# Will this change to a Trainium2 kernel pass its check?

The kernel runs 3 model parts in a row (vith, stable3, phimoe) on the 8 cores of one Trainium2 chip. It is written with Tile and Bass and kept as a source tree under src/, which a build step joins into one file. The check builds it, runs it in the instruction-level simulator with the race detector on, and compares the outputs with a reference. The source before the change passes.

## The change

~~~diff
--- a/src/common/norm.py
+++ b/src/common/norm.py
@@ -19,7 +19,8 @@
 def shift_of(env, mean, rstd):
     rows, n = rstd.shape
     shift = env.small.tile([rows, n], F32, name=f"bn_shift{n}")
-    env.nc.vector.scalar_tensor_tensor(shift[:], mean, -1.0, rstd, op0=OP.mult, op1=OP.mult)
+    env.nc.gpsimd.tensor_tensor(shift[:], mean, rstd, op=OP.mult)
+    env.nc.gpsimd.tensor_scalar_mul(shift[:], shift[:], -1.0)
     return shift[:]
 def normalize(env, out, x, mean, rstd):
     env.nc.vector.tensor_scalar(out, x, mean, rstd, OP.subtract, OP.mult)
--- a/src/phimoe/expert.py
+++ b/src/phimoe/expert.py
@@ -10,7 +10,7 @@
             last = mm.group(env, ps[:, n, :], [(turn.features(env.h_all[:, i, :], c.KT, first + n), sel[:, i, :]) for i in range(2)])
         for n in range(4):
             k = first + n
-            norm.gain_bias(env, "act" if n % 2 else "dve", hT[:, k, :], ps[:, n, :], env.consts.column("phimoe_g_m", k), env.consts.column("phimoe_b_m", k))
+            norm.gain_bias(env, "act" if first % 8 else "dve", hT[:, k, :], ps[:, n, :], env.consts.column("phimoe_g_m", k), env.consts.column("phimoe_b_m", k))
     return hT, last
 def hidden(env, e, hT, bank, copy=0):
     nc, w = env.nc, env.w_in[e][:].rearrange("p k (j m) -> p k m j", m=c.FT)
--- a/src/schedule.py
+++ b/src/schedule.py
@@ -61,7 +61,7 @@
     oproj.piece(env, c.R, 1)
     oproj.piece(env, c.R, 2)
     h2 = ln2.normalize(env, c.R)
-    warm.pe(env, 20, 7)
+    warm.pe(env, 20, 0)
     up.run(env, c.Z, [lambda: ln2.turned(env, c.R, h2), lambda: ln2.keep(env, c.R)], fold.weight_steps(env),
            lambda last: env.stream.start(moe_load.up(env, 0), after=last))
     lm_hand.open_exchanges(env)
@@ -74,7 +74,7 @@
     for m in range(3):
         sums.finish(m)
     warm.pe(env, 8, 3)
-    lm_hand.run(env, env.y0[c.Z][0:c.Z.own, :], 6)
+    lm_hand.run(env, env.y0[c.Z][0:c.Z.own, :], (6, 7))
     down.run(env, c.R)
     warm.pe(env, 8, 6)
 def stable3(env):
--- a/src/stable3/attn.py
+++ b/src/stable3/attn.py
@@ -57,8 +57,9 @@
         pt = env.bank(bank, [128, 3, 128], BF16, "mixT3")
         for n, (at, width) in enumerate(c.MIX):
             turn.block(env, pt[0:width, n, :], self.rows[:, at:at + width])
-        mm.copy(env, "act", env.mixT3[:, 0:2, self.here], pt[:, 0:2, :])
-        mm.copy(env, "dve", env.mixT3[0:64, 2, self.here], pt[0:64, 2, :])
+        engine = "dve" if self.i % 2 else "act"
+        mm.copy(env, engine, env.mixT3[:, 0:2, self.here], pt[:, 0:2, :])
+        mm.copy(env, engine, env.mixT3[0:64, 2, self.here], pt[0:64, 2, :])
 def units(env, half):
     return [Unit(env, half, pair) for pair in range(c.HEADS // PAIR)]
 
--- a/src/stable3/hand.py
+++ b/src/stable3/hand.py
@@ -8,16 +8,15 @@
     env.zT_all = [env.place("stable3.zT_all", x) for x in range(2)]
     for x in range(2):
         env.moves["zT", x] = Exchange(env, env.zT_all[x])
-def run(env, z, bank):
+def run(env, z, banks):
     mean, rstd = norm.stats_of(env, [[z[:, at:at + width] for at, width in cuts()]], c.EPS)
     zn = env.place("stable3.zn")
     norm.normalize(env, zn[:], z, mean, rstd)
-    pt = env.bank(bank, [128, c.KT, c.OWN], BF16, "zT")
     for x in range(2):
-        zT = env.place("stable3.zT", x)
-        for k in range(N * x, N * x + N):
-            turn.block(env, pt[:, k, :], turn.features(zn, c.KT, k))
-        mm.copy(env, "act" if x else "dve", zT[:], pt[:, N * x:N * x + N, :])
+        zT, pt = env.place("stable3.zT", x), env.bank(banks[x], [128, N, c.OWN], BF16, "zT")
+        for k in range(N):
+            turn.block(env, pt[:, k, :], turn.features(zn, c.KT, N * x + k))
+        mm.copy(env, "act" if x else "dve", zT[:], pt[:])
         env.moves["zT", x].gather(zT, "R p k j -> S p R k j")
 def begin_spread(env):
     env.h3T = [env.place("stable3.hT", i) for i in range(c.TILES)]
--- a/src/vith/attn.py
+++ b/src/vith/attn.py
@@ -48,12 +48,12 @@
         attend.divide(env, rows[:].rearrange("p (h e) -> p h e", h=c.HEADS), ps[:], c.HEADS, c.HD)
     def turn(self, n):
         env, rows = self.env, self.rows[n]
-        pt = env.bank((attend.SCORES[1], attend.SCORES[1] + 1)[n % 2], [128, 2, 128], BF16, "mixT")
-        turn.block(env, pt[:, 0, :], rows[:, 0:128])
-        turn.block(env, pt[0:32, 1, :], rows[:, 128:160])
+        pA, pB = (env.bank(attend.SCORES[1] + x, [128, 128], BF16, "mixT") for x in range(2))
+        turn.block(env, pA[:], rows[:, 0:128])
+        turn.block(env, pB[0:32, :], rows[:, 128:160])
         own = slice(16 * n, 16 * n + 16)
-        mm.copy(env, "act", self.sendA[:, :, own], pt[:, 0, :].rearrange("p (s b) -> p s b", b=16))
-        mm.copy(env, "dve", self.sendB[:, :, own], pt[0:32, 1, :].rearrange("p (s b) -> p s b", b=16))
+        mm.copy(env, "act", self.sendA[:, :, own], pA[:].rearrange("p (s b) -> p s b", b=16))
+        mm.copy(env, "dve", self.sendB[:, :, own], pB[0:32, :].rearrange("p (s b) -> p s b", b=16))
     def send(self):
         self.env.moves[self.g, "mix"].send(("rearrange", self.sendA, "R p S j -> S p R j", {}),
                                            ("rearrange", self.sendB, "R (x b) S j -> S (R b) x j", {"b": 16}))
--- a/src/vith/front.py
+++ b/src/vith/front.py
@@ -1,7 +1,7 @@
 from src.common import mm, norm, turn
 from src.common.env import BF16
 from src.vith import config as c
-TURN, QKV, HEADS = (0, 1, 2), (3, 4), (5, 6)
+TURN, QKV, HEADS = (0, 1, 2, 7), (3, 4), (5, 6)
 class Rows:
     def __init__(self, env, i):
         self.env, self.i = env, i
@@ -16,14 +16,14 @@
             norm.normalize(env, self.xn[:], x[:], self.mean, self.rstd)
 def turn_pair(env, pair):
     cols = slice(pair[0].i * 128, (pair[1].i + 1) * 128)
-    for first in range(0, c.KT, 4):
-        ks = range(first, min(first + 4, c.KT))
-        ps = env.bank(TURN[first // 4], [128, len(ks), 256], BF16, "hT")
+    for first in range(0, c.KT, 8):
+        ks = range(first, min(first + 8, c.KT))
+        ps = [env.bank(TURN[first // 4 + odd], [128, len(ks) // 2, 256], BF16, "hT") for odd in range(2)]
         for n, k in enumerate(ks):
             for x, rows in enumerate(pair):
-                turn.block(env, ps[:, n, x * 128:(x + 1) * 128], turn.features(rows.xn, c.KT, k))
+                turn.block(env, ps[n % 2][:, n // 2, x * 128:(x + 1) * 128], turn.features(rows.xn, c.KT, k))
         for n, k in enumerate(ks):
-            norm.gain_bias(env, "act" if k % 2 else "dve", env.hT[:, k, cols], ps[:, n, :],
+            norm.gain_bias(env, "act" if n % 2 else "dve", env.hT[:, k, cols], ps[n % 2][:, n // 2, :],
                            env.consts.column("vith_g_a", k), env.consts.column("vith_b_a", k))
 def products(env, i):
     nc, ps = env.nc, env.bank(QKV[i % 2], [128, c.QKV], name="qkv")
@@ -31,14 +31,15 @@
     for k in range(c.KT):
         nc.tensor.matmul(ps[:], env.hT[:, k, i * 128:(i + 1) * 128], env.w_qkv[:, :, k, :], start=False, stop=k == c.KT - 1)
     qk = env.place("vith.qk", i % 3)
-    mm.copy(env, "act", qk[:], ps[:, 0:320])
-    mm.copy(env, "dve", env.v[:, i, :, 0:c.HD], ps[:, 320:480].rearrange("p (h e) -> p h e", h=2))
+    engine = "dve" if i % 2 else "act"
+    mm.copy(env, engine, qk[:], ps[:, 0:320])
+    mm.copy(env, engine, env.v[:, i, :, 0:c.HD], ps[:, 320:480].rearrange("p (h e) -> p h e", h=2))
     return qk
 def heads(env, i, qk):
     pt = env.bank(HEADS[i % 2], [c.HD, 4, 128], BF16, "qkT")
     for n in range(4):
         turn.block(env, pt[:, n, :], qk[:, n * c.HD:(n + 1) * c.HD])
-    mm.copy(env, "dve" if i % 2 else "act", env.qkT[0:c.HD, :, i * 128:(i + 1) * 128], pt[:])
+    mm.copy(env, "act" if i % 2 else "dve", env.qkT[0:c.HD, :, i * 128:(i + 1) * 128], pt[:])
 def begin(env):
     env.hT, env.v = env.place("vith.hT"), env.place("vith.v")
     env.rows = r = [Rows(env, i) for i in range(c.TILES)]
--- a/src/vith/ln2.py
+++ b/src/vith/ln2.py
@@ -3,12 +3,15 @@
 from src.common.exchange import Exchange
 from src.vith import config as c
 def normalize(env, g):
-    x1 = env.x1[g][:].rearrange("p n d -> p (n d)")[:, 0:c.DIM]
-    mean, rstd = norm.stats_of(env, [[x1[:, at:at + width] for at, width in c.cuts()]], c.EPS)
-    h2, half = env.place(g.buf("h2")), c.DIM // 2
+    mean, rstd = norm.stats_of(env, [[x[:] for x in env.x1[g]]], c.EPS)
+    h2 = env.place(g.buf("h2"))
     shift = norm.shift_of(env, mean, rstd)
-    norm.apply(env, "act", h2[:, 0:half], x1[:, 0:half], rstd, shift)
-    norm.normalize(env, h2[:, half:], x1[:, half:], mean, rstd)
+    for n, (at, width) in enumerate(c.cuts()):
+        out, x = h2[:, at:at + width], env.x1[g][n][:]
+        if n == 0:
+            norm.apply(env, "act", out, x, rstd, shift)
+        else:
+            norm.normalize(env, out, x, mean, rstd)
     return h2
 def open_exchanges(env, g):
     env.h2T_all[g] = [env.place(g.buf("h2T_all"), x) for x in range(2)]
@@ -16,21 +19,23 @@
         env.moves[g, "h2T", x] = Exchange(env, env.h2T_all[g][x])
 def turned(env, g, h2):
     n = c.KT // 2
-    pt = env.bank(6 if g is c.Z else 7, [128, c.KT, g.own], BF16, "h2T")
-    for k in range(c.KT):
-        turn.block(env, pt[:, k, :], turn.features(h2, c.KT, k))
     for x in range(2):
         h2T = env.place(g.buf("h2T"), x)
+        ps = [env.bank(bank, [128, n, g.own], BF16, "h2T") for bank in (6, 7)]
         for k in range(n):
-            norm.gain_bias(env, "act" if k % 2 else "dve", h2T[:, k, :], pt[:, n * x + k, :],
+            turn.block(env, ps[k % 2][:, k, :], turn.features(h2, c.KT, n * x + k))
+        for k in range(n):
+            norm.gain_bias(env, "act" if k % 2 else "dve", h2T[:, k, :], ps[k % 2][:, k, :],
                            env.consts.column("vith_g_m", n * x + k), env.consts.column("vith_b_m", n * x + k))
         env.moves[g, "h2T", x].gather(h2T, "R p k j -> S p R k j")
 def keep(env, g):
-    x1 = env.x1[g][:].rearrange("p n d -> p (n d)")[:, 0:c.DIM]
     hi, lo = env.x1_parts[g]
-    mm.copy(env, "act", hi[0:g.own, :], x1)
-    env.nc.vector.tensor_sub(lo[0:g.own, :], x1, hi[0:g.own, :])
-    env.nc.vector.tensor_add(lo[0:g.own, :], lo[0:g.own, :], env.b_down[0:g.own, :])
+    for n, (at, width) in enumerate(c.cuts()):
+        cols = (slice(0, g.own), slice(at, at + width))
+        mm.copy(env, "act", hi[cols], env.x1[g][n][:])
+        env.nc.vector.tensor_sub(lo[cols], env.x1[g][n][:], hi[cols])
+    own = slice(0, g.own)
+    env.nc.vector.tensor_add(lo[own, :], lo[own, :], env.b_down[own, :])
 def clear(env, g):
     env.x1_parts[g] = env.place(g.buf("x1_hi")), env.place(g.buf("x1_lo"))
     for part in env.x1_parts[g]:
--- a/src/vith/oproj.py
+++ b/src/vith/oproj.py
@@ -1,9 +1,9 @@
 from src.vith import config as c
 def begin(env, g):
-    env.x1[g] = env.bank(0 if g is c.Z else 3, [g.own, 3, 512], name="x1")
+    env.x1[g] = [env.bank((0 if g is c.Z else 3) + n, [g.own, width], name="x1") for n, (_, width) in enumerate(c.cuts())]
 def piece(env, g, n):
     nc, (gotA, gotB), (at, width) = env.nc, env.got_mix[g], c.cuts()[n]
-    out, cols = env.x1[g][:, n, 0:width], slice(at, at + width)
+    out, cols = env.x1[g][n][:], slice(at, at + width)
     nc.tensor.matmul(out, env.consts.ones[0:1, 0:g.own], env.b_o[:, cols], start=True, stop=False)
     nc.tensor.matmul(out, env.consts.ident[0:g.own, 0:g.own], env.x_own[g][:, cols], start=False, stop=False)
     for r in range(8):
~~~

## Review

The change moves PSUM banks, engines and a warm-up bank in front.py, ln2.py, oproj.py, hand.py, the two attn.py, norm.py, expert.py and schedule.py. This listing of files is to show where bank allocation is defined and where warm.pe takes a bank.

~~~text
$ grep -rnE 'def bank|env\.bank\(|warm\.pe\(|def pe' src
src/stable3/reduce.py:14:            ps = env.bank(banks[(3 * side + n) % len(banks)], [32, width], name="y1")
src/stable3/hand.py:15:    pt = env.bank(bank, [128, c.KT, c.OWN], BF16, "zT")
src/stable3/attn.py:17:        ps = env.bank(attend.SCORES[n], [128, PAIR, 512], name="s_tr3")
src/stable3/attn.py:24:        ps = self.env.bank(bank, [128, PAIR, 256], name="max_row3")
src/stable3/attn.py:35:        ps = env.bank(attend.WEIGHTS[j % 2], [128, PAIR, 256], name="s_rt3")
src/stable3/attn.py:50:        ps = env.bank(bank, [128, c.HEADS, c.HD + 1], name="mix3")
src/stable3/attn.py:57:        pt = env.bank(bank, [128, 3, 128], BF16, "mixT3")
src/stable3/fold.py:22:            self.ps = env.bank(self.banks[n], [128, c.WIDTH], F32, "bias3")
src/stable3/qkv.py:12:            ps[n] = env.bank(self.banks[n], [128, c.WIDTH], name="qkv3")
src/stable3/qkv.py:24:        pt = env.bank(bank, [c.HD, 2 * c.HEADS, 128], BF16, "qkT3")
src/stable3/oproj.py:15:            ps = env.bank(banks[(2 * n + i) % len(banks)], [128, width], name="o3")
src/schedule.py:37:    warm.pe(env, 22, 7)
src/schedule.py:64:    warm.pe(env, 20, 7)
src/schedule.py:76:    warm.pe(env, 8, 3)
src/schedule.py:79:    warm.pe(env, 8, 6)
src/schedule.py:92:    warm.pe(env, 10, 2)
src/schedule.py:101:    warm.pe(env, 20, 0)
src/common/warm.py:7:def pe(env, n, bank):
src/common/warm.py:8:    ps = env.bank(bank, [P, 512], name="warm")
src/common/arena.py:60:    def bank(self, first, shape, dtype, name="ps"):
src/common/env.py:22:    def bank(self, first, shape, dtype=F32, name="ps"):
src/vith/down.py:13:            ps = env.bank(BANKS[(g.tiles * m + n) % 3], [128, width], name="down")
src/vith/reduce.py:11:        ps, cols = env.bank(self.banks[m], [g.own, width], name="y0"), slice(at, at + width)
src/vith/ln2.py:19:    pt = env.bank(6 if g is c.Z else 7, [128, c.KT, g.own], BF16, "h2T")
src/vith/front.py:21:        ps = env.bank(TURN[first // 4], [128, len(ks), 256], BF16, "hT")
src/vith/front.py:29:    nc, ps = env.nc, env.bank(QKV[i % 2], [128, c.QKV], name="qkv")
src/vith/front.py:38:    pt = env.bank(HEADS[i % 2], [c.HD, 4, 128], BF16, "qkT")
src/vith/attn.py:20:        ps = env.bank(attend.SCORES[n % 2], [128, 2, 512], name="s_tr")
src/vith/attn.py:26:        ps = env.bank(attend.ROWS, [128, len(self.heads), g.tokens], name="max_row")
src/vith/attn.py:34:        ps = env.bank(attend.WEIGHTS[j % 2], [128, n, self.g.tokens], name="s_rt")
src/vith/attn.py:44:        ps = env.bank((attend.MIX, attend.SCORES[0])[n % 2], [128, c.HEADS, c.HD + 1], name="mix")
src/vith/attn.py:51:        pt = env.bank((attend.SCORES[1], attend.SCORES[1] + 1)[n % 2], [128, 2, 128], BF16, "mixT")
src/vith/up.py:14:            self.ps[f] = env.bank(BANKS[g][f], [128, 8, g.own], name="up")
src/vith/oproj.py:3:    env.x1[g] = env.bank(0 if g is c.Z else 3, [g.own, 3, 512], name="x1")
src/phimoe/expert.py:8:        ps = env.bank(banks[first // 4 % len(banks)], [128, 4, 2 * c.CHUNK], name="hT3")
src/phimoe/expert.py:17:    ps = env.bank(bank, [128, c.FT, c.CHUNK], name="up3")
src/phimoe/expert.py:28:    ps = env.bank(bank, [2 * c.CHUNK, 512], name="down3")
src/phimoe/expert.py:35:    ps = env.bank(bank, [128, 512], name="back3")
src/phimoe/layer.py:35:        ps, at = env.bank(2 * half + n, [c.OWN, 512], name="y2"), half * c.HALF + n * 512
src/phimoe/route.py:21:    ps = env.bank(bank, [128, 3, c.EXPERTS], F32, "route")
(41 lines in all)
~~~

Banks are placed by env.bank in common/env.py line 22 and common/arena.py line 60, and warm.pe takes a bank at six sites in schedule.py. Does arena.py release the earlier tile of a bank when a new tile is placed on it?

~~~text
$ cat -n src/common/arena.py | sed -n '1,80p'
1	import random
2	from dataclasses import dataclass
3	from concourse import mybir
4	from src.common import clock
5	BANK = 2048
6	GRAIN = 64
7	@dataclass(frozen=True)
8	class Buf:
9	    name: str
10	    shape: tuple
11	    dtype: object
12	    first: str
13	    last: str
14	    copies: int = 1
15	    @property
16	    def bytes(self):
17	        n = mybir.dt.size(self.dtype)
18	        for d in self.shape[1:]:
19	            n *= d
20	        return -(-n // GRAIN) * GRAIN
21	    @property
22	    def life(self):
23	        return clock.at(self.first), clock.at(self.last)
24	def _fit(bufs):
25	    placed, offsets = [], {}
26	    for b in bufs:
27	        size, (lo, hi) = b.bytes * b.copies, b.life
28	        assert lo <= hi, f"{b.name}: lives backwards"
29	        at = 0
30	        for o, n in sorted((o, n) for o, n, (s, e) in placed if s <= hi and lo <= e):
31	            if at + size <= o:
32	                break
33	            at = max(at, o + n)
34	        placed.append((at, size, (lo, hi)))
35	        offsets[b.name] = at
36	    return offsets, max(o + n for o, n, _ in placed)
37	def solve(bufs, limit):
38	    rng = random.Random(1)
39	    by_size = sorted(bufs, key=lambda b: (-b.bytes * b.copies, b.name))
40	    best = _fit(by_size)
41	    for _ in range(400):
42	        if best[1] <= limit:
43	            break
44	        best = min(best, _fit(sorted(by_size, key=lambda b: -b.bytes * b.copies * rng.uniform(0.5, 2))), key=lambda f: f[1])
45	    assert best[1] <= limit, f"the buffers need {best[1]} bytes of {limit}"
46	    return best
47	class Arena:
48	    def __init__(self, sbuf, psum, bufs, limit):
49	        self.sbuf, self.psum = sbuf, psum
50	        self.bufs = {b.name: b for b in bufs}
51	        assert len(self.bufs) == len(bufs), "two buffers of one name"
52	        self.offsets, self.peak = solve(bufs, limit)
53	        self.count = 0
54	    def place(self, name, copy=0):
55	        b = self.bufs[name]
56	        assert 0 <= copy < b.copies
57	        self.count += 1
58	        label = f"{name.replace('.', '_')}_{self.count}"
59	        return self.sbuf.tile(list(b.shape), b.dtype, name=label, tag=label, offset=self.offsets[name] + copy * b.bytes)
60	    def bank(self, first, shape, dtype, name="ps"):
61	        self.count += 1
62	        label = f"{name}_{self.count}"
63	        return self.psum.tile(list(shape), dtype, name=label, tag=label, offset=first * BANK)
~~~

What is the order of steps in schedule.py up to line 80, and which bank numbers and steps lie beside the changed warm.pe and lm_hand.run lines?

~~~text
$ cat -n src/schedule.py | sed -n '1,80p'
1	import concourse.bass as bass
2	from concourse import mybir
3	from src.common import attend, consts, warm
4	from src.common.arena import Arena
5	from src.common.consts import Consts
6	from src.common.rank0 import Rank0
7	from src.common.stream import Stream
8	from src.phimoe import config as mc, hand as moe_hand, layer as moe, load as moe_load, plan as moe_plan, route
9	from src.stable3 import fold, hand as lm_hand, layer, load as lm_load, oproj as lm_oproj, plan as lm_plan, reduce as lm_reduce
10	from src.vith import attn, config as c, down, front, ln2, load, oproj, plan, reduce, up
11	PE, ACT, DVE, POOL = (getattr(mybir.EngineType, name) for name in ("PE", "Activation", "DVE", "Pool"))
12	SBUF_BYTES = 205 * 1024
13	def run(env, stack):
14	    tc, nc = env.tc, env.nc
15	    bufs = consts.BUFFERS + warm.BUFFERS + plan.BUFFERS + lm_plan.BUFFERS + moe_plan.BUFFERS
16	    sbuf = stack.enter_context(tc.tile_pool(name="arena", bufs=1))
17	    psum = stack.enter_context(tc.tile_pool(name="banks", bufs=1, space=bass.MemoryType.PSUM))
18	    env.small = stack.enter_context(tc.tile_pool(name="small", bufs=4))
19	    env.arena = Arena(sbuf, psum, bufs, SBUF_BYTES)
20	    print("arena peak", env.arena.peak)
21	    env.stream, env.rank0, env.moves = Stream(env), Rank0(env), {}
22	    env.x1, env.x1_parts, env.h2T_all, env.hidT, env.got, env.y0, env.got_mix, env.got3, env.w_in = {}, {}, {}, {}, {}, {}, {}, {}, {}
23	    with tc.manual_schedule(engines={PE, ACT, DVE, POOL}):
24	        begin(env)
25	        vith(env)
26	        stable3(env)
27	        phimoe(env)
28	def begin(env):
29	    env.consts = k = Consts(env)
30	    warm.begin(env)
31	    env.stream.start([k.columns_load(0)] + load.first(env) + [k.columns_load(1)] + lm_load.qkv(env) + load.rest(env) + lm_load.rest(env)
32	                     + moe_load.gates(env))
33	    load.own_rows(env)
34	    env.qkT = env.place("vith.qkT")
35	    attend.pad(env, env.qkT, 2)
36	    k.make_columns(0)
37	    warm.pe(env, 22, 7)
38	    front.begin(env)
39	def constants(env):
40	    env.consts.rest()
41	    env.consts.make_columns(1)
42	    fold.columns(env)
43	    for g in c.GROUPS:
44	        attn.open_exchange(env, g)
45	    route.constants(env)
46	def vith(env):
47	    front.run(env, constants)
48	    for g in c.GROUPS:
49	        ln2.open_exchanges(env, g)
50	        ln2.clear(env, g)
51	    attn.run(env, fold.Bias(env, (attend.MIX, *attend.WEIGHTS)).steps())
52	    for g in c.GROUPS:
53	        oproj.begin(env, g)
54	    for n in range(3):
55	        oproj.piece(env, c.Z, n)
56	    h2 = ln2.normalize(env, c.Z)
57	    oproj.piece(env, c.R, 0)
58	    ln2.turned(env, c.Z, h2)
59	    down.open_exchanges(env, c.Z)
60	    ln2.keep(env, c.Z)
61	    oproj.piece(env, c.R, 1)
62	    oproj.piece(env, c.R, 2)
63	    h2 = ln2.normalize(env, c.R)
64	    warm.pe(env, 20, 7)
65	    up.run(env, c.Z, [lambda: ln2.turned(env, c.R, h2), lambda: ln2.keep(env, c.R)], fold.weight_steps(env),
66	           lambda last: env.stream.start(moe_load.up(env, 0), after=last))
67	    lm_hand.open_exchanges(env)
68	    down.open_exchanges(env, c.R)
69	    layer.begin(env)
70	    sums = reduce.Reduce(env, c.Z, (0, 1, 2))
71	    down.run(env, c.Z, [lambda m=m: sums.begin(m) for m in range(3)])
72	    up.run(env, c.R)
73	    moe.prepare(env)
74	    for m in range(3):
75	        sums.finish(m)
76	    warm.pe(env, 8, 3)
77	    lm_hand.run(env, env.y0[c.Z][0:c.Z.own, :], 6)
78	    down.run(env, c.R)
79	    warm.pe(env, 8, 6)
80	def stable3(env):
~~~

Placement in arena.py is by explicit offset, with no release call in those lines; schedule.py runs ln2.turned and ln2.keep for group R inside up.run of group Z. Which banks does vith/up.py hold while those callbacks run, given the new use of banks 6 and 7 in ln2.turned?

~~~text
$ cat -n src/vith/up.py | sed -n '1,70p'
1	from concourse import mybir
2	from src.common import mm
3	from src.vith import config as c
4	ACT = mybir.ActivationFunctionType
5	BANKS = {c.Z: (6, 0, 1, 2, 3), c.R: (6, 3, 6, 3, 6)}
6	class Up:
7	    def __init__(self, env, g):
8	        self.env, self.g = env, g
9	        env.hidT[g] = env.place(g.buf("hidT"))
10	        self.ps = {}
11	    def half(self, f, x):
12	        env, g, n = self.env, self.g, c.KT // 2
13	        if x == 0:
14	            self.ps[f] = env.bank(BANKS[g][f], [128, 8, g.own], name="up")
15	        w = env.w_up[:].rearrange("p k (m f) -> p k f m", f=c.FT)
16	        for k in range(n):
17	            self.last = env.nc.tensor.matmul(self.ps[f][:], w[:, n * x + k, f, :], env.h2T_all[g][x][:, :, k, :], start=x == 0 and k == 0, stop=x == 1 and k == n - 1)
18	    def gelu(self, f):
19	        g = self.g
20	        out = self.env.hidT[g][:, f, :].rearrange("p (i s b) -> p s i b", i=g.tiles, s=8)
21	        self.env.nc.scalar.activation(out, self.ps[f][:].rearrange("p s (i b) -> p s i b", b=16), ACT.Gelu_apprx_tanh,
22	                                      bias=self.env.consts.column("vith_b_up", f))
23	def run(env, g, between=(), fillers=(), middle=None):
24	    up, fillers = Up(env, g), list(fillers)
25	    if g is c.R:
26	        for f in range(c.FT):
27	            up.half(f, 0)
28	            up.half(f, 1)
29	            up.gelu(f)
30	        return
31	    for x in range(2):
32	        for f in range(c.FT):
33	            up.half(f, x)
34	            if x == 0 and f < len(between):
35	                between[f]()
36	            if x == 1:
37	                up.gelu(f)
38	            if fillers:
39	                fillers.pop(0)()
40	        if x == 0 and middle:
41	            middle(up.last)
42	    for filler in fillers:
43	        filler()
~~~

vith/up.py answers: up places its f=0 tile on bank 6 (BANKS line 5), runs its first half, calls between[0] (turned for R, whose new tiles take 6 and 7), and uses that tile again at x==1. That is the weightiest hazard. Others: front bank 7, mixT on two banks, lm_hand bank 7, the single-bank x1 tiles, gpsimd shift. Which banks are SCORES, ROWS, WEIGHTS and MIX in common/attend.py?

~~~text
$ cat -n src/common/attend.py | sed -n '1,70p'
1	from concourse import mybir
2	from src.common import mm, turn
3	from src.common.env import BF16, F32
4	OP = mybir.AluOpType
5	AX = mybir.AxisListType
6	ACT = mybir.ActivationFunctionType
7	ROW = 96
8	SCORES, WEIGHTS, ROWS, MIX = (0, 2), (4, 5), 6, 7
9	def pad(env, qkT, heads):
10	    env.nc.gpsimd.memset(qkT[64:128, :, :], 0.0)
11	    env.nc.gpsimd.memset(qkT[ROW:ROW + 1, heads:2 * heads, :], 1.0)
12	def row_max(env, out, scores):
13	    axis = AX.XY if len(scores.shape) == 3 and out.shape[-1] == 1 else AX.X
14	    env.nc.vector.tensor_reduce(out, scores, axis=axis, op=OP.max)
15	def max_to_row(env, ps, m):
16	    env.nc.tensor.matmul(ps, m, env.consts.neg_ident[:], start=True, stop=True)
17	def weights(env, out, scores, scale):
18	    env.nc.scalar.activation(out, scores, ACT.Exp, scale=scale)
19	def divide(env, out, ps, heads, width):
20	    inv = env.small.tile([128, heads, 1], F32, name="inv")
21	    env.nc.vector.reciprocal(inv[:], ps[:, :, width:width + 1])
22	    env.nc.vector.tensor_mul(out, ps[:, :, 0:width], inv[:].to_broadcast([128, heads, width]))
23	def weave(fronts, backs):
24	    total, done = len(fronts), 0
25	    for n, back in enumerate(backs):
26	        while done < total and done * len(backs) <= n * total:
27	            fronts[done]()
28	            done += 1
29	        back()
30	    for front in fronts[done:]:
31	        front()
~~~

In vith/attn.py, what tiles does turn place, and in which order do scores and mix run?

~~~text
$ cat -n src/vith/attn.py | sed -n '1,80p'
1	from concourse import mybir
2	from src.common import attend, mm, turn
3	from src.common.env import BF16
4	from src.common.exchange import Exchange
5	from src.vith import config as c
6	ACT = mybir.ActivationFunctionType
7	class Unit:
8	    def __init__(self, env, g, heads):
9	        self.env, self.g, self.heads = env, g, heads
10	        self.q, self.k = env.qkT, env.qkT[:, c.HEADS:, :]
11	    def fronts(self):
12	        self.m = self.env.small.tile([128, len(self.heads), self.g.tiles], BF16, name="row_max")
13	        return [lambda x=x, n=n: self._front(x, n) for x in range(len(self.heads)) for n in range(self.g.tiles)]
14	    def backs(self):
15	        if self.heads[0] == 0:
16	            self.env.pT[self.g] = self.env.place(self.g.buf("pT"))
17	        return [lambda j=j: self._back(j) for j in range(c.TILES)]
18	    def _front(self, x, n):
19	        env, h, here = self.env, self.heads[x], slice((self.g.first + n) * 128, (self.g.first + n + 1) * 128)
20	        ps = env.bank(attend.SCORES[n % 2], [128, 2, 512], name="s_tr")
21	        for y in range(2):
22	            env.nc.tensor.matmul(ps[:, y, 0:384], self.q[:, h, here], self.k[:, h, y * 384:(y + 1) * 384], start=True, stop=True)
23	        attend.row_max(env, self.m[:, x, n:n + 1], ps[:, :, 0:384])
24	    def rows(self):
25	        env, g, first = self.env, self.g, self.heads[0]
26	        ps = env.bank(attend.ROWS, [128, len(self.heads), g.tokens], name="max_row")
27	        row = ps[attend.ROW:attend.ROW + 1, :, :]
28	        for x in range(len(self.heads)):
29	            for n in range(g.tiles):
30	                attend.max_to_row(env, row[:, x, n * 128:(n + 1) * 128], self.m[:, x, n:n + 1])
31	        mm.copy(env, "act", self.q[attend.ROW:attend.ROW + 1, first:first + len(self.heads), g.cols], row)
32	    def _back(self, j):
33	        env, first, n = self.env, self.heads[0], len(self.heads)
34	        ps = env.bank(attend.WEIGHTS[j % 2], [128, n, self.g.tokens], name="s_rt")
35	        for x, h in enumerate(self.heads):
36	            env.nc.tensor.matmul(ps[:, x, :], self.k[:, h, j * 128:(j + 1) * 128], self.q[:, h, self.g.cols], start=True, stop=True)
37	        attend.weights(env, env.pT[self.g][:, first:first + n, j, :], ps[:], c.SCALE)
38	class Mix:
39	    def __init__(self, env, g):
40	        self.env, self.g, self.rows = env, g, {}
41	        self.sendA, self.sendB = env.place(g.buf("mixA")), env.place(g.buf("mixB"))
42	    def values(self, n):
43	        env, pT = self.env, self.env.pT[self.g]
44	        ps = env.bank((attend.MIX, attend.SCORES[0])[n % 2], [128, c.HEADS, c.HD + 1], name="mix")
45	        for h in range(c.HEADS):
46	            mm.group(env, ps[:, h, :], [(pT[:, h, j, n * 128:(n + 1) * 128], env.v[:, j, h, :]) for j in range(c.TILES)])
47	        rows = self.rows[n] = env.place("vith.mix", n % 3)
48	        attend.divide(env, rows[:].rearrange("p (h e) -> p h e", h=c.HEADS), ps[:], c.HEADS, c.HD)
49	    def turn(self, n):
50	        env, rows = self.env, self.rows[n]
51	        pt = env.bank((attend.SCORES[1], attend.SCORES[1] + 1)[n % 2], [128, 2, 128], BF16, "mixT")
52	        turn.block(env, pt[:, 0, :], rows[:, 0:128])
53	        turn.block(env, pt[0:32, 1, :], rows[:, 128:160])
54	        own = slice(16 * n, 16 * n + 16)
55	        mm.copy(env, "act", self.sendA[:, :, own], pt[:, 0, :].rearrange("p (s b) -> p s b", b=16))
56	        mm.copy(env, "dve", self.sendB[:, :, own], pt[0:32, 1, :].rearrange("p (s b) -> p s b", b=16))
57	    def send(self):
58	        self.env.moves[self.g, "mix"].send(("rearrange", self.sendA, "R p S j -> S p R j", {}),
59	                                           ("rearrange", self.sendB, "R (x b) S j -> S (R b) x j", {"b": 16}))
60	def open_exchange(env, g):
61	    env.got_mix[g] = env.place(g.buf("gotA")), env.place(g.buf("gotB"))
62	    env.moves[g, "mix"] = Exchange(env, *env.got_mix[g])
63	def run(env, fillers):
64	    env.pT = {}
65	    z0, z1, r = Unit(env, c.Z, (0,)), Unit(env, c.Z, (1,)), Unit(env, c.R, (0, 1))
66	    attend.weave(z0.fronts(), fillers)
67	    front = z1.fronts()
68	    front[0]()
69	    z0.rows()
70	    attend.weave(front[1:], z0.backs())
71	    front = r.fronts()
72	    front[0]()
73	    z1.rows()
74	    attend.weave(front[1:], z1.backs())
75	    z, back = Mix(env, c.Z), r.backs()
76	    z.values(0)
77	    r.rows()
78	    z.values(1)
79	    for n in range(4):
80	        back[n]()
~~~

Which pages of docs mention tile release, overlapping offsets or a deadlock in a manual schedule?

~~~text
$ grep -rnE 'overlap|released|[Dd]eadlock|manual_schedule' docs
(library or docs, not printed)
~~~

docs/trainium-docs/programming-models/02-tile.md lines 48 and 62 hold the rule for hand-placed tiles. What does it say of a tile used again after a newer tile overlaps its bytes?

~~~text
$ cat -n docs/trainium-docs/programming-models/02-tile.md | sed -n '40,72p'
(library or docs, not printed)
~~~

02-tile.md line 48 answers: a new tile's first write waits for the last use of earlier written tiles on its bytes. The up tile on bank 6 is last used by gelu(0), which stands behind turned(R). In which order do turn, values and back run at the end of run?

~~~text
$ cat -n src/vith/attn.py | sed -n '75,110p'
75	    z, back = Mix(env, c.Z), r.backs()
76	    z.values(0)
77	    r.rows()
78	    z.values(1)
79	    for n in range(4):
80	        back[n]()
81	        z.turn(n)
82	        if n < 2:
83	            z.values(n + 2)
84	    z.send()
85	    back[4]()
86	    back[5]()
87	    mm.load_table(env, ACT.Gelu_apprx_tanh)
88	    m = Mix(env, c.R)
89	    m.values(0)
90	    m.values(1)
91	    m.turn(0)
92	    m.turn(1)
93	    m.send()
~~~

vith/attn.py line 81 places mixT between values. What calls does common/turn.py use?

~~~text
$ cat -n src/common/turn.py | sed -n '1,30p'
1	def block(env, out, x):
2	    rows = x.shape[0]
3	    env.nc.tensor.transpose(out, x, env.consts.ident[:rows, :rows])
4	def features(x, tiles, k):
5	    return x.rearrange("t (p k) -> t k p", k=tiles)[:, k, :]
~~~

The changed lm_hand.run takes bank 7 for its second tile and keeps bank 6 for the first. Which banks does vith/down.py hold near lm_hand?

~~~text
$ cat -n src/vith/down.py | sed -n '1,50p'
1	from src.common import mm
2	from src.common.exchange import Exchange
3	from src.vith import config as c
4	BANKS = (4, 5, 7)
5	def open_exchanges(env, g):
6	    env.got[g] = [env.place(g.buf("got"), m) for m in range(3)]
7	    for m, (_, width) in enumerate(c.cuts()):
8	        env.moves[g, "down", m] = Exchange(env, env.got[g][m][:, :, 0:width])
9	def run(env, g, between=()):
10	    for m, (at, width) in enumerate(c.cuts()):
11	        part = env.place(g.buf("part"), m)
12	        for n in range(g.tiles):
13	            ps = env.bank(BANKS[(g.tiles * m + n) % 3], [128, width], name="down")
14	            mm.group(env, ps[:], [(env.hidT[g][:, f, n * 128:(n + 1) * 128], env.w_down[:, f, at:at + width]) for f in range(c.FT)])
15	            mm.copy(env, "act" if n % 2 else "dve", part[:, n, 0:width], ps[:])
16	        env.moves[g, "down", m].scatter(part[:, :, 0:width], "R (S b) i d -> S (R b) i d", b=16)
17	        if m < len(between):
18	            between[m]()
~~~

vith/down.py banks 4, 5 and 7, and reduce banks 0 to 2 for group Z, lie near lm_hand, and so do up.run(R) on banks 6 and 3 and warm.pe on banks 3 and 6. 02-tile.md line 48 gave the wait rule, and the order of the PE instructions now decides whether it can be met. What do the docs on programming models say of manual_schedule and program order?

~~~text
$ grep -rnE 'manual_schedule|program order' docs/trainium-docs/programming-models/02-tile.md
(library or docs, not printed)
~~~

02-tile.md line 184 answers: each engine listed in a manual schedule issues its instructions in the written order, and schedule.py lines 11 and 23 list PE, Activation, DVE and Pool. With line 48 on overlapping tiles, this closes a cycle on bank 6. Does the check on the changed kernel report that cycle as a deadlock?

## Verdict

1. The change makes ln2.turned place tiles on banks 6 and 7 for both groups; before, group R took bank 7 alone.
2. schedule.py line 65 passes turned(R) as between[0] of up.run(Z). up.py line 5 gives f=0 bank 6; lines 31 to 35 run half(0, 0), then turned(R). half(0, 1) and gelu(0) follow in the x=1 pass, on the same tile. Bank 7 kept turned(R) apart.
3. Now its first transpose into bank 6 must wait for the last use of the up tile (02-tile.md line 48), gelu(0) on scalar. gelu(0) needs half(0, 1) on tensor, written after that transpose. The manual schedule (schedule.py line 23, 02-tile.md line 184) keeps written order, so the transpose waits on work behind itself: a cycle.
4. keep(R) reads banks 3 to 5 at between[1], before half(4, 0) places bank 3: no cycle there. warm.pe on bank 0 follows keep(Z), line 60.
5. mixT on banks 2 and 3 stands beside mix on 7 and 0 (attn.py lines 44 and 81). lm_hand's bank 7 has down(Z) before it, with copies already written (down.py lines 13 to 15). Front's bank 7 follows warm.pe, line 37.
6. Open: numeric effect of the gpsimd shift, and the full stable3 and phimoe bank lives; they weigh less. Step 3 decides: likely the build stops.

Forecast: deadlock.

## The check

~~~text
tile_stack_vith_stable3_phimoe.py: 44 modules, 1480 lines
E   concourse.bass_interp.DeadlockException: Deadlock detected!
E   Tile phimoe_w_down_368_3045 (needed by I-5140, InstRemoteWaitInc from src/common/stream.py:12) is waiting for a slot of tag 'phimoe_w_down_368' (without tag= or offset=, a tile's tag is its name) of pool 'arena' (bufs=1); live tiles on the bytes of that tag's free slots: stable3_w_lo_16_127.
E   Tile h2T_178_1193 (needed by I-1195, InstMatmult from src/common/turn.py:3) is waiting for a slot of tag 'h2T_178' (without tag= or offset=, a tile's tag is its name) of pool 'banks' (bufs=1); live tiles on the bytes of that tag's free slots: up_176_1186.
E   If tiles on the same bytes must be live at the same time, give one of them other bytes, for example with offset= or a larger ring window.
Core 0 deadlocked waiting for tile slot phimoe_w_down_368_3045 (space=SB, bytes=2097152, tag=Some("phimoe_w_down_368_arena_95")) in I-5140
Core 0 deadlocked waiting for tile slot h2T_178_1193 (space=PSUM, bytes=262144, tag=Some("h2T_178_banks_98")) in I-1195
(cores stuck: [0]; every core's waits and its program are in check.log)
1 failed
~~~

## Finding the cause

The check answers yes: the build stopped with h2T_178_1193 waiting on bank bytes held live by up_176_1186, and phimoe_w_down_368 waiting on stable3_w_lo_16. What do the waits in check.log show around I-1195 and those tiles?

~~~text
$ grep -rnE 'I-1195\b|up_176|h2T_17[0-9]|w_lo_16' check.log
3:Core 0, ins I-1196, InstMatmult from src/common/turn.py:3 deadlocked waiting for instruction I-1195, InstMatmult from src/common/turn.py:3 to start in instruction I-1196
4:Core 0, ins I-1197, InstMatmult from src/common/turn.py:3 deadlocked waiting for instruction I-1195, InstMatmult from src/common/turn.py:3 to start in instruction I-1197
9:Core 0, ins I-1199, InstMatmult from src/common/turn.py:3 deadlocked waiting for instruction I-1195, InstMatmult from src/common/turn.py:3 to start in instruction I-1199
12:Core 0, ins I-1200, InstTensorScalarPtr from src/common/norm.py:31 deadlocked waiting for instruction I-1195, InstMatmult from src/common/turn.py:3 to complete in instruction I-1200
31:Core 0, ins I-1210, InstMatmult from src/common/turn.py:3 deadlocked waiting for instruction I-1195, InstMatmult from src/common/turn.py:3 to start in instruction I-1210
5700:Core 0, ins I-5101, BassTilePoolBoundary (release boundary of pool banks) from src/main.py:16 deadlocked waiting for instruction I-1195, InstMatmult from src/common/turn.py:3 to complete in instruction I-5101
7821:Core 0, ins I-5102, BassTilePoolBoundary (release boundary of pool arena) from src/main.py:16 deadlocked waiting for instruction I-1195, InstMatmult from src/common/turn.py:3 to complete in instruction I-5102
10831:Core 0, ins I-5146, BassTileRelease from test_sim_stack_vith_stable3_phimoe.py::865 deadlocked waiting for instruction I-1195, InstMatmult from src/common/turn.py:3 to complete in instruction I-5146
11716:Core 0, ins I-5357, BassTileRelease from test_sim_stack_vith_stable3_phimoe.py::865 deadlocked waiting for instruction I-1195, InstMatmult from src/common/turn.py:3 to complete in instruction I-5357
15155:Core 0 deadlocked waiting for tile slot h2T_178_1193 (space=PSUM, bytes=262144, tag=Some("h2T_178_banks_98")) in instruction I-1195
17200:I-161:  SP DMACopy out=[sym_ap(stable3_w_lo_16_127)] in=[sym_ap(stable3_w_q)] queue=qSPDynamicHW mode=Copy oob_is_err=True cce_op=AluOpType.bypass single_packet=False ant_dge_precooked=True  update:S[load_1_10]+=16 layer=timed_kernel
17201:I-162:  SP DMACopy out=[sym_ap(stable3_w_lo_16_127)] in=[sym_ap(stable3_w_k)] queue=qSPDynamicHW mode=Copy oob_is_err=True cce_op=AluOpType.bypass single_packet=False ant_dge_precooked=True  update:S[load_1_10]+=16 layer=timed_kernel
17202:I-163:  SP DMACopy out=[sym_ap(stable3_w_lo_16_127)] in=[sym_ap(stable3_w_v)] queue=qSPDynamicHW mode=Copy oob_is_err=True cce_op=AluOpType.bypass single_packet=False ant_dge_precooked=True  update:S[load_1_10]+=16 layer=timed_kernel
20759:E   Tile phimoe_w_down_368_3045 (needed by I-5140, InstRemoteWaitInc from src/common/stream.py:12) is waiting for a slot of tag 'phimoe_w_down_368' (without tag= or offset=, a tile's tag is its name) of pool 'arena' (bufs=1); live tiles on the bytes of that tag's free slots: stable3_w_lo_16_127.
[cut]
~~~

What is the text of the changed turned and keep in vith/ln2.py?

~~~text
$ cat -n src/vith/ln2.py | sed -n '1,45p'
1	from src.common import mm, norm, turn
2	from src.common.env import BF16
3	from src.common.exchange import Exchange
4	from src.vith import config as c
5	def normalize(env, g):
6	    mean, rstd = norm.stats_of(env, [[x[:] for x in env.x1[g]]], c.EPS)
7	    h2 = env.place(g.buf("h2"))
8	    shift = norm.shift_of(env, mean, rstd)
9	    for n, (at, width) in enumerate(c.cuts()):
10	        out, x = h2[:, at:at + width], env.x1[g][n][:]
11	        if n == 0:
12	            norm.apply(env, "act", out, x, rstd, shift)
13	        else:
14	            norm.normalize(env, out, x, mean, rstd)
15	    return h2
16	def open_exchanges(env, g):
17	    env.h2T_all[g] = [env.place(g.buf("h2T_all"), x) for x in range(2)]
18	    for x in range(2):
19	        env.moves[g, "h2T", x] = Exchange(env, env.h2T_all[g][x])
20	def turned(env, g, h2):
21	    n = c.KT // 2
22	    for x in range(2):
23	        h2T = env.place(g.buf("h2T"), x)
24	        ps = [env.bank(bank, [128, n, g.own], BF16, "h2T") for bank in (6, 7)]
25	        for k in range(n):
26	            turn.block(env, ps[k % 2][:, k, :], turn.features(h2, c.KT, n * x + k))
27	        for k in range(n):
28	            norm.gain_bias(env, "act" if k % 2 else "dve", h2T[:, k, :], ps[k % 2][:, k, :],
29	                           env.consts.column("vith_g_m", n * x + k), env.consts.column("vith_b_m", n * x + k))
30	        env.moves[g, "h2T", x].gather(h2T, "R p k j -> S p R k j")
31	def keep(env, g):
32	    hi, lo = env.x1_parts[g]
33	    for n, (at, width) in enumerate(c.cuts()):
34	        cols = (slice(0, g.own), slice(at, at + width))
35	        mm.copy(env, "act", hi[cols], env.x1[g][n][:])
36	        env.nc.vector.tensor_sub(lo[cols], env.x1[g][n][:], hi[cols])
37	    own = slice(0, g.own)
38	    env.nc.vector.tensor_add(lo[own, :], lo[own, :], env.b_down[own, :])
39	def clear(env, g):
40	    env.x1_parts[g] = env.place(g.buf("x1_hi")), env.place(g.buf("x1_lo"))
41	    for part in env.x1_parts[g]:
42	        for row in (32, 64):
43	            if row >= g.own:
44	                env.nc.gpsimd.memset(part[row:row * 2, :], 0.0)
~~~

check.log answers: I-1195, a transpose of vith_h2_r, waits for the slot of h2T_178_1193 behind up_176_1186, and later instructions of turned wait for I-1195 to start or complete. ln2.py line 24 takes banks 6 and 7 for both groups. Does another even bank for group R let the build finish, with nothing else of the change failing?

The message names h2T_178_1193 waiting for bytes that up_176_1186 keeps live; I-1195 reads vith_h2_r, so it is the group R call. up.py line 14 places the f=0 tile on bank 6, half(0, 0) writes it, and between[0] then runs turned(R). The new line 24 of ln2.py takes banks 6 and 7 for both groups, so the first transpose into bank 6 waits for gelu(0), which needs half(0, 1), written later on PE. Bank 2 is free of this: x1 of group Z has its last read there in keep(Z), before up.run, and up places f=3 on it after turned(R). The wait of phimoe_w_down_368 on stable3_w_lo_16 likely follows from the same stop.

~~~diff
--- a/src/vith/ln2.py
+++ b/src/vith/ln2.py
@@ -21,7 +21,7 @@
     n = c.KT // 2
     for x in range(2):
         h2T = env.place(g.buf("h2T"), x)
-        ps = [env.bank(bank, [128, n, g.own], BF16, "h2T") for bank in (6, 7)]
+        ps = [env.bank(bank, [128, n, g.own], BF16, "h2T") for bank in (6 if g is c.Z else 2, 7)]
         for k in range(n):
             turn.block(env, ps[k % 2][:, k, :], turn.features(h2, c.KT, n * x + k))
         for k in range(n):
~~~

The build likely finishes and the check likely passes: turned(R) splits its transposes over banks 2 and 7, neither of which holds an up tile then. What stays open is the stable3 and phimoe part of the change, whose bank lives were not traced in full.

~~~text
tile_stack_vith_stable3_phimoe.py: 44 modules, 1480 lines
Relative error of output 0 in the simulator: 3.467e-03
Relative error of output 1 in the simulator: 5.079e-03
Relative error of output 2 in the simulator: 6.134e-03
1 passed
~~~

## Why

The build stopped because ln2.turned for group R, called between the two halves of vith/up.py's f=0 tile, placed its first h2T tile on that tile's PSUM bank, 6. The first transpose, I-1195, waited for up_176_1186 to free the bytes; that tile's last use, gelu(0), needed half(0, 1), written later on PE. schedule.py line 23 lists PE in a manual_schedule region, where a listed engine issues in written order (02-tile.md). Moving group R's even bank from 6 to 2 was the one edit made, and the check then passed. The wait of phimoe_w_down_368 went with it; its link was not isolated. In these runs, turned(R) between the halves of up's bank 6 tile failed on banks 6 and 7 and held on bank 7 alone and on banks 2 and 7.

Read before the verdict: src/common/arena.py:1-80, src/schedule.py:1-80, src/vith/up.py:1-70, src/common/attend.py:1-70, src/vith/attn.py:1-80, docs/trainium-docs/programming-models/02-tile.md:40-72, src/vith/attn.py:75-110, src/common/turn.py:1-30, src/vith/down.py:1-50.
